# Will this change to a Trainium2 kernel pass its check?

The kernel runs 3 model parts in a row (vitl, musicgen, llama1b) on the 8 cores of one Trainium2 chip. It is written with Tile and Bass and kept as a source tree under src/, which a build step joins into one file. The check builds it, runs it in the instruction-level simulator with the race detector on, and compares the outputs with a reference. The source before the change passes.

## The change

~~~diff
--- a/src/common/exchange.py
+++ b/src/common/exchange.py
@@ -2,12 +2,22 @@
 GROUP = [list(range(CORES))]
 def opened(k, outs, stream=None):
     return k.tc.collective(replica_groups=GROUP, shared_outs=outs, sems=len(outs), stream=stream)
+COUNTS = {}
+def probe(cc, i, inc):
+    sem = cc.sems[i].sem
+    base = COUNTS.get(sem.num, 0)
+    COUNTS[sem.num] = base + inc
+    with cc.tc.tile_critical(name="probe", done={}):
+        for v in range(2, inc + 1, 2):
+            cc.tc.nc.scalar.wait_ge(sem, base + v)
 def gather(cc, i, every, mine, pattern="R p f -> S p R f"):
     inc = cc.remote_dma_broadcast_einops(every, mine, remote_sem=cc.sems[i], repeat=pattern)
     cc.wait_inc(cc.sems[i], inc, acquire=[every])
+    probe(cc, i, inc)
 def scatter(cc, i, got, mine, pattern="R p S f -> S p R f"):
     inc = cc.remote_dma_broadcast_einops(got, mine, remote_sem=cc.sems[i], rearrange=pattern)
     cc.wait_inc(cc.sems[i], inc, acquire=[got])
+    probe(cc, i, inc)
 def flat(t):
     return t[:].rearrange("p r k t -> p r (k t)") if len(t.shape) == 4 else t[:].rearrange("p k t -> p (k t)")
 
~~~

## Review

The change adds a probe of waits on the scalar engine with a running base count kept in COUNTS per semaphore number. Where does src/ use gather, scatter, opened, collective, wait_inc, and any semaphore clear?

~~~text
$ grep -rnE 'gather\(|scatter\(|opened\(|collective\(|wait_inc|wait_ge|sem_clear|tile_critical|COUNTS|\.sems' src
src/vitl/norm_in.py:19:        nc.vector.wait_ge(st, at + 2)
src/vitl/norm_in.py:22:        nc.vector.wait_ge(root, 2 * n + 2)
src/vitl/norm_in.py:24:        nc.tensor.wait_ge(norm, n + 1)
src/vitl/norm_in.py:34:    with k.tc.tile_critical(name="vitl_norm_in", done=done):
src/vitl/norm_in.py:37:        nc.scalar.wait_ge(st, 3)
src/vitl/norm_in.py:43:        nc.vector.wait_ge(sums, 2)
src/vitl/norm_in.py:45:        nc.vector.wait_ge(st, 7)
src/vitl/norm_in.py:47:        nc.scalar.wait_ge(st, 6)
src/vitl/norm_in.py:49:        nc.scalar.wait_ge(st, 8)
src/vitl/norm_in.py:59:    with k.tc.tile_critical(name="vitl_gains", done=done):
src/vitl/inputs.py:8:    with k.tc.tile_critical(name="vitl_x", done={(s, 16): whole(k.xs[t]) for t, s in enumerate(came)}):
src/vitl/inputs.py:14:    with k.tc.tile_critical(name="vitl_clear", done={(cleared, 2): whole(k.own, k.mixR)}):
src/vitl/inputs.py:20:    with k.tc.tile_critical(name="vitl_inputs", done=done):
src/vitl/finish.py:5:    (k.s_fold,) = k.sems("fold", "rows")
src/vitl/finish.py:9:    with k.tc.tile_critical(name="vitl_finish", done=done):
src/vitl/blocks.py:17:        exchange.gather(cc, q, exchange.flat(k.hAll[q]), exchange.flat(k.hOwn[q]))
src/vitl/blocks.py:19:    exchange.scatter(cc, 0, mixes(k), k.mixT[:].rearrange("p (s t) -> p s t", s=8))
src/vitl/blocks.py:22:        exchange.scatter(cc, g, mlp.messages(k, g), k.part[g][:])
src/vitl/blocks.py:24:    return exchange.opened(k, [exchange.flat(t) for t in k.hAll])
src/vitl/blocks.py:27:    with exchange.opened(k, [mixes(k)]) as cc:
src/vitl/blocks.py:38:    with exchange.opened(k, [mlp.messages(k, g) for g in range(mlp.PIECES)]) as cc:
src/musicgen/cross.py:9:    with k.tc.tile_critical(name="cross_q", done=done):
src/musicgen/cross.py:21:            nc.vector.wait_ge(mm, g + 1)
src/musicgen/cross.py:33:            nc.tensor.wait_ge(exp, 2 * g - 2)
src/musicgen/cross.py:39:        nc.vector.wait_ge(score, g + 1)
src/musicgen/cross.py:42:        nc.vector.wait_ge(exp, 2 * g + 2)
src/musicgen/cross.py:44:        nc.vector.wait_ge(total, g + 1)
src/musicgen/cross.py:48:        nc.vector.wait_ge(turn, g + 1)
src/musicgen/cross.py:51:        nc.tensor.wait_ge(even, g + 1)
src/musicgen/cross.py:58:        nc.vector.wait_ge(mixed, i + 1)
src/musicgen/cross.py:63:    with k.tc.tile_critical(name="cross", done=done):
src/musicgen/cross.py:67:            nc.tensor.wait_ge(norm, 2 * g + 2)
src/musicgen/cross.py:69:                nc.tensor.wait_ge(even, g - 1)
src/musicgen/cross.py:80:            nc.scalar.wait_ge(low, m // 2 + 1)
src/musicgen/source.py:13:    with k.tc.tile_critical(name="source", done=done):
src/musicgen/source.py:17:        nc.vector.wait_ge(turned, 1)
src/musicgen/source.py:19:        nc.tensor.wait_ge(copied, 1)
src/musicgen/source.py:27:        nc.vector.wait_ge(mm, 1)
src/musicgen/source.py:30:def gather(k):
src/musicgen/source.py:31:    with exchange.opened(k, [exchange.flat(k.ckv)], stream="rows") as cc:
(159 lines in all)
~~~

The printed part shows exchange callers in src/vitl/blocks.py and src/musicgen/source.py, but 159 lines were cut at 40. Which lines of src/ hold exchange callers, semaphore clears and loops that repeat collectives?

~~~text
$ grep -rnE 'exchange\.|collective|wait_inc|sem_clear|clear_sem|remote_dma|tc\.For|for_loop|COUNTS|\.sems\[' src
src/vitl/blocks.py:17:        exchange.gather(cc, q, exchange.flat(k.hAll[q]), exchange.flat(k.hOwn[q]))
src/vitl/blocks.py:19:    exchange.scatter(cc, 0, mixes(k), k.mixT[:].rearrange("p (s t) -> p s t", s=8))
src/vitl/blocks.py:22:        exchange.scatter(cc, g, mlp.messages(k, g), k.part[g][:])
src/vitl/blocks.py:24:    return exchange.opened(k, [exchange.flat(t) for t in k.hAll])
src/vitl/blocks.py:27:    with exchange.opened(k, [mixes(k)]) as cc:
src/vitl/blocks.py:38:    with exchange.opened(k, [mlp.messages(k, g) for g in range(mlp.PIECES)]) as cc:
src/musicgen/source.py:31:    with exchange.opened(k, [exchange.flat(k.ckv)], stream="rows") as cc:
src/musicgen/source.py:32:        exchange.gather(cc, 0, exchange.flat(k.ckv), exchange.flat(k.ckvOwn))
src/musicgen/blocks.py:20:    with exchange.opened(k, [common_blocks.mixes(k)]) as cc:
src/musicgen/blocks.py:39:    with exchange.opened(k, [mlp.messages(k, g) for g in range(mlp.PIECES)]) as cc:
src/common/rank0.py:11:            cc.remote_dma(slot, rows, remote_sem=cc.sems[0], pid=to.peer_pid, routing_id=to.peer_routing_id, dma_engine_mask=to.peer_dma_mask)
src/common/rank0.py:13:            cc.wait_inc(cc.sems[0], len(mine) * sum(engines(arm.logical + s, s) for s in range(CORES)), acquire=[s for own in slots for s in own])
src/common/rows_out.py:13:    with exchange.opened(k, [k.y_all[i][:, :, :]], stream="rows") as cc:
src/common/exchange.py:4:    return k.tc.collective(replica_groups=GROUP, shared_outs=outs, sems=len(outs), stream=stream)
src/common/exchange.py:6:    inc = cc.remote_dma_broadcast_einops(every, mine, remote_sem=cc.sems[i], repeat=pattern)
src/common/exchange.py:7:    cc.wait_inc(cc.sems[i], inc, acquire=[every])
src/common/exchange.py:9:    inc = cc.remote_dma_broadcast_einops(got, mine, remote_sem=cc.sems[i], rearrange=pattern)
src/common/exchange.py:10:    cc.wait_inc(cc.sems[i], inc, acquire=[got])
src/llama1b/down.py:40:    return exchange.opened(k, [t[:] for t in k.lparts])
src/llama1b/down.py:43:        exchange.scatter(cc, n, k.lparts[n][:], k.lpart[n][:])
src/llama1b/down.py:56:    with exchange.opened(k, [k.lall[:]]) as cc:
src/llama1b/rows.py:46:    return exchange.opened(k, [exchange.flat(k.uAll)])
src/llama1b/rows.py:48:    exchange.gather(cc, 0, exchange.flat(k.uAll), exchange.flat(k.uOwn))
~~~

Where in the library are the collective context, wait_inc and the remote broadcast defined?

~~~text
$ grep -rnE 'def (collective|wait_inc|remote_dma_broadcast|remote_dma_broadcast_einops|tile_critical|wait_ge)|class .*Collective|remote_sem' lib/concourse
(library or docs, not printed)
~~~

The exchange callers are listed: vitl, musicgen, llama1b and rows_out; rank0 uses its own path. Where are the classes TileCollectiveContext and MonotonicSemaphore defined?

~~~text
$ grep -rnE '^class (TileCollectiveContext|MonotonicSemaphore|.*CollectiveSem.*)|    def (collective|wait_inc|inc_expected|sync_wait|sem)\(|def sem_clear|MonotonicSemaphore\(' lib/concourse
(library or docs, not printed)
~~~

The class TileCollectiveContext lies at lib/concourse/tile.py line 603 with wait_inc at line 727, and collective at line 2266. How does wait_inc count, and on which engine does it wait?

~~~text
$ cat -n lib/concourse/tile.py | sed -n '700,779p'
(library or docs, not printed)
~~~

How are the semaphores of collective, at lib/concourse/tile.py line 2266, allocated?

~~~text
$ cat -n lib/concourse/tile.py | sed -n '2266,2345p'
(library or docs, not printed)
~~~

By default the marker of wait_inc executes nothing, and slots come from a ring. Hazards: (a) partial counts from eight senders form a semaphore race, (b) absolute bases may be wrong on a shared slot, (c) the critical without dependencies is ordered ahead of its sends, a deadlock. What do the docs say of these?

~~~text
$ grep -rnE 'REBASE|[Rr]ebase|tile_critical|semaphore race|SemaphoreRace|SemRace|different increments|ambiguous (wait|inc)' docs
(library or docs, not printed)
~~~

The docs grep pointed to docs/trainium-docs/programming-models/02-tile.md lines 118 to 171 on critical sections; REBASE is the reset of descriptor rings rather than of semaphores. Which accesses and semaphores does a section with done={} wait for, and where may the scheduler place it?

~~~text
$ cat -n docs/trainium-docs/programming-models/02-tile.md | sed -n '112,182p'
(library or docs, not printed)
~~~

Does tile.py, whose _collective_alloc began at line 2324, say that ring slots are monotonic, reset, or shared between collectives?

~~~text
$ cat -n lib/concourse/tile.py | sed -n '2345,2424p'
(library or docs, not printed)
~~~

02-tile.md says that with done= each body instruction is held back by prior work on whatever tensors it uses, and that a section whose wait needs an earlier ordinary instruction can run ahead of it and hang unless it has a NoSync add_manual_dep on it; for the code above the section in the same iteration, and inside the same innermost arm, loop, stage, block or context, a tc.no_sync_barrier() placed directly ahead of it can serve instead. The lines of tile.py use monotonic semaphores for the barrier and do not say it of the slots. Does the race detector reject a wait below the total that several senders can meet?

~~~text
$ grep -rnE '[Ss]emaphore|ambig|reorder|monoton|wait' lib/concourse/race_detector.pyi
(library or docs, not printed)
~~~

For the placement hazard, does src/ impose an order on the schedule, through manual_schedule, issue_after, a no_sync_barrier or manual dependencies, that would hold the new section behind the sends?

~~~text
$ grep -rnE 'manual_schedule|issue_after|no_sync_barrier|add_manual_dep|priority|TileContext\(|tc\.block|in_order|schedul|strict_bb' src
src/main.py:3:from src import schedule
src/main.py:16:    schedule.run(Kernel(tc, ins, outs))
src/schedule.py:32:    with k.tc.manual_schedule():
~~~

src/schedule.py line 32 opens manual_schedule, likely keeping the section in traced order; the lines of race_detector.pyi name a SemaphoreRace class without its rule. Do the docs state when the detector reports a wait that increments of several unordered senders can meet?

~~~text
$ grep -rnE '[Rr]ace detector|[Rr]ace.detect|SemaphoreRace|[Uu]nordered.*increment|increment.*unordered|partial.*(count|wait)|(several|different|two|many) (engines|queues|DMAs|cores|senders|peers).*(semaphore|increment)|(semaphore|increment).*(in either order|any order)' docs
(library or docs, not printed)
~~~

The docs lines showed no rule of the detector for such waits; 05-dma-engines.md line 152 speaks of the 16 counts of one DMA, where a value below 16 leaves open which bytes have landed. The ordering inside manual_schedule and the detector's rule stay open. Does the check report a semaphore race at the partial waits?

## Verdict

1. After each wait_inc, gather and scatter in src/common/exchange.py now add scalar waits for base+2, base+4 and so on, up to base+inc, with done={} and no tensors in the body.
2. Before, wait_inc was a marker that executes nothing by default (tile.py line 745), and later accesses of the acquired buffer waited for the declared arrivals.
3. Placement: By item 10 of 02-tile.md a section can run ahead of an earlier ordinary instruction that its wait needs, and hang, unless it has a NoSync add_manual_dep on it or a tc.no_sync_barrier() directly ahead of it, which can stand in for such dependencies on code that precedes the section in its own iteration and within its innermost arm, loop, For_i_pipelined stage, block or context; this one has neither. src/schedule.py line 32 opens manual_schedule, which likely holds it in traced order on the scalar engine. How manual_schedule orders the section was not read, so a deadlock stays open.
4. Base: COUNTS misses the increments on a ring slot that src/common/rank0.py sends at line 11 and declares at line 13. A base too low lets a wait pass early, and no tensor depends on the probe. The initial slot value was not read and stays open.
5. Partial waits: GROUP sends from 8 cores to one slot. tile.py lines 2360 to 2363 ask for a slot per separately awaited set of transfers, because by the count alone a second transfer of one peer looks like a first one of another. Partial counts of one set are not named there, but base+2 can likely be met by different senders' increments.
6. Reuse: slots come from a ring, and a collective's ready signal waits until what was declared so far on its own slots has come in (tile.py lines 2422 to 2424; the slots of the previous collective for the same key count too, unless that one settled them). Whether it also waits for this raw scalar wait was not read; likely not.
7. Step 5 weighs most. race_detector.pyi line 42 has SemaphoreRace, but its rule was not read. The likely outcome is a semaphore race.

Forecast: semaphore race.

## The check

~~~text
tile_stack_vitl_musicgen_llama1b.py: 39 modules, 1346 lines
E   concourse.bass_interp.WorkerRaceCondition: Worker process crashed during simulation: 4 (exit code 1), 6 (exit code 1), 7 (exit code 1), 8 (exit code 1)
E   Worker 4 raised bass_rust.SemaphoreRace: Activation (I-695) waits for semaphore $146 collective_0_88 >= 2, which can be met by core 7 (I-686) (incremented it to 2) and also by core 3 (I-686) (incremented it to 4): on hardware the wait may pass after either.
E   (The other workers' errors are in this exception's `raised`, and on stderr.)
1 failed
~~~

## Finding the cause

The run answered with a SemaphoreRace: Activation I-695 waits for collective_0_88 >= 2, which core 7 and core 3 can each meet in steps of 2. Whether the count base also holds for all users of a slot is open. Which lines of tile.py name take_collective_slots and the size of the ring?

~~~text
$ grep -rnE 'take_collective_slots|_collective_slots|collective_ring|COLLECTIVE_SLOTS|n_collective|num_collective|_taking_of|collective_\{' lib/concourse/tile.py
(library or docs, not printed)
~~~

The message names a wait for 2 but not the other users of a slot. src/common/rank0.py was listed as calling remote_dma and wait_inc on cc.sems[0] directly. What total does it declare there?

~~~text
$ cat -n src/common/rank0.py | sed -n '1,30p'
1	from concourse import mybir
2	from concourse.replica_groups import get_cc_xor_peer_info
3	from src.common.dims import CORES
4	ARMS = 128
5	def send(k, cc, slots, mine):
6	    engines = lambda core, r: get_cc_xor_peer_info(core, r).peer_dma_mask.bit_count()
7	    for arm in k.tc.SwitchCoreId([mybir.EngineType.Pool], n=ARMS):
8	        r = arm.logical % CORES
9	        to = get_cc_xor_peer_info(arm.logical, r)
10	        for slot, rows in zip(slots[r], mine):
11	            cc.remote_dma(slot, rows, remote_sem=cc.sems[0], pid=to.peer_pid, routing_id=to.peer_routing_id, dma_engine_mask=to.peer_dma_mask)
12	        if r == 0:
13	            cc.wait_inc(cc.sems[0], len(mine) * sum(engines(arm.logical + s, s) for s in range(CORES)), acquire=[s for own in slots for s in own])
14	def store(k, out, rows):
15	    for arm in k.tc.SwitchCoreId([mybir.EngineType.SP], n=ARMS):
16	        if arm.logical % CORES == 0:
17	            k.nc.sync.dma_start(out=out, in_=rows)
~~~

Which semaphores and instructions do the SemaphoreRace messages of the workers in check.log name?

~~~text
$ grep -rnE 'SemaphoreRace|waits for semaphore|exchange\.py|WARN|warning' check.log
31:bass_rust.SemaphoreRace: core 7 (I-686) increments semaphore 146:collective_0_88 from 2 to 4 and is ordered neither after Activation (I-695)'s wait for it >= 2 nor after core 5 (I-686) (incremented it to 2), which that wait counted: on hardware it may land first and be what that wait saw instead.
47:bass_rust.SemaphoreRace: core 5 (I-686) increments semaphore 146:collective_0_88 from 2 to 4 and is ordered neither after Activation (I-695)'s wait for it >= 2 nor after core 7 (I-686) (incremented it to 2), which that wait counted: on hardware it may land first and be what that wait saw instead.
61:bass_rust.SemaphoreRace: Activation (I-695) waits for semaphore $146 collective_0_88 >= 2, which can be met by core 7 (I-686) (incremented it to 2) and also by core 6 (I-686) (incremented it to 6): on hardware the wait may pass after either.
75:bass_rust.SemaphoreRace: Activation (I-695) waits for semaphore $146 collective_0_88 >= 2, which can be met by core 7 (I-686) (incremented it to 2) and also by core 3 (I-686) (incremented it to 4): on hardware the wait may pass after either.
90:E   Worker 4 raised bass_rust.SemaphoreRace: Activation (I-695) waits for semaphore $146 collective_0_88 >= 2, which can be met by core 7 (I-686) (incremented it to 2) and also by core 3 (I-686) (incremented it to 4): on hardware the wait may pass after either.
~~~

check.log shows core 5, 6, 7 and 3 increments of the one slot meeting the wait for 2, and rank0 adds to cc.sems[0] outside COUNTS, so a ring slot it shares would spoil the base. What size has the ring of slots in lib/concourse?

~~~text
$ grep -rnE 'collective_slots|COLLECTIVE_SEM|num_collective_sem|collective_sems|RING_SLOTS|ring of collective|collective semaphores' lib/concourse
(library or docs, not printed)
~~~

Which lines of src/ call rank0.send and rows_out?

~~~text
$ grep -rnE 'rank0|rows_out|PIECES =|LAYERS =|source\.gather|TileContext|collective_sem|Kernel\(' src
src/main.py:16:    schedule.run(Kernel(tc, ins, outs))
src/musicgen/blocks.py:1:from src.common import affine, exchange, heads, mlp, outproj, rownorm, rows_out, selfattn
src/musicgen/blocks.py:25:    source.gather(k)
src/musicgen/blocks.py:26:    rows_out.send(k, 0)
src/schedule.py:2:from src.common import affine, consts, heads, mlp, outproj, rownorm, rows_out, selfattn, vectors
src/schedule.py:27:    rows_out.place(k)
src/schedule.py:69:    rows_out.keep(k)
src/schedule.py:91:    rows_out.keep(k)
src/schedule.py:92:    rows_out.send(k, 1)
src/schedule.py:93:    rows_out.store(k, 0)
src/schedule.py:94:    rows_out.store(k, 1)
src/common/rows_out.py:1:from src.common import exchange, rank0
src/common/rows_out.py:5:    (k.s_kept,) = k.sems("rows_out", "kept")
src/common/rows_out.py:9:    with k.tc.tile_critical(name="rows_out", done={(k.s_kept, 1): whole(k.rows_sent, k.hi)}):
src/common/rows_out.py:14:        rank0.send(k, cc, slots, [k.rows_sent[PAD * c : PAD * c + OWN, :] for c in range(2)])
src/common/rows_out.py:16:    rank0.store(k, k.outs[i][:, :], k.y_all[i][:, :, :].rearrange("r p f -> (r p) f"))
src/common/mlp.py:5:PIECES = 2
src/llama1b/down.py:1:from src.common import exchange, rank0
src/llama1b/down.py:57:        rank0.send(k, cc, [[k.lall[:, r, :]] for r in range(8)], [k.lown[:]])
~~~

The schedule module opens manual_schedule at line 32. In which order does src/schedule.py issue the parts that open collectives?

~~~text
$ cat -n src/schedule.py | sed -n '1,60p'
1	from src import weights
2	from src.common import affine, consts, heads, mlp, outproj, rownorm, rows_out, selfattn, vectors
3	from src.common.stream import Stream
4	from src.llama1b import combine, down, gate_up, residual
5	from src.llama1b import plan as llama_plan
6	from src.llama1b import rows as llama_rows
7	from src.musicgen import blocks as musicgen
8	from src.musicgen import cross
9	from src.musicgen import plan as musicgen_plan
10	from src.musicgen import source
11	from src.vitl import blocks as vitl
12	from src.vitl import finish, inputs, norm_in
13	from src.vitl import plan as vitl_plan
14	def place(k):
15	    k.col, k.cols, k.vec_rows = {}, [], []
16	    vitl_plan.place(k)
17	    rownorm.place(k)
18	    heads.place(k)
19	    selfattn.place(k)
20	    outproj.place(k)
21	    affine.place(k)
22	    mlp.place(k)
23	    finish.place(k)
24	    musicgen_plan.place(k)
25	    llama_plan.place(k)
26	    residual.place(k)
27	    rows_out.place(k)
28	    k.stream = Stream(k)
29	    k.go, k.s_pool = k.sems("stream", "go pool")
30	def run(k):
31	    place(k)
32	    with k.tc.manual_schedule():
33	        start(k)
34	        vitl_layer(k)
35	        musicgen_layer(k)
36	        llama_layer(k)
37	def start(k):
38	    load = k.stream.load
39	    consts.first(k)
40	    consts.rest(k)
41	    inputs.clear(k)
42	    pid = k.nc.gpsimd.partition_id()
43	    inputs.positions(k)
44	    load(weights.FIRST)
45	    vectors.load(k, vectors.FIRST, k.nc.scalar, k.stream.sem[7])
46	    load(weights.START[:1])
47	    vectors.load(k, vectors.REST, k.nc.sync, k.s_kept)
48	    inputs.rows(k, pid)
49	    residual.build(k, pid)
50	    load(weights.START[1:])
51	    load(weights.VITL_OUT, (k.go, 2))
52	    load(weights.VITL_FEED_FORWARD, (k.go, 3))
53	    load(weights.VITL_FINISH, (k.go, 4))
54	    norm_in.run(k)
55	    vectors.turn(k, 0, (0, 1))
56	    norm_in.gains(k)
57	def vitl_layer(k):
58	    vitl.attention(k)
59	    vectors.turn(k, 1, (4, 5))
60	    vitl.feed_forward_gains(k)
~~~

rank0.send runs from rows_out.send 0 at musicgen/blocks.py line 26, so its slot is taken between exchange slots; the ring size was not shown as a number. In which order does src/musicgen/blocks.py take slots?

~~~text
$ cat -n src/musicgen/blocks.py | sed -n '1,48p'
1	from src.common import affine, exchange, heads, mlp, outproj, rownorm, rows_out, selfattn
2	from src.common.dims import ACT, CHUNKS, P
3	from src.common.order import whole
4	from src.musicgen import source
5	from src.musicgen.config import L
6	from src.vitl import blocks as common_blocks
7	def spread(k):
8	    moved, tile = k.s_kept, common_blocks.hT_all(k)
9	    done = {(moved, n + 1): whole(k.hT[kt]) for n, kt in enumerate(rownorm.ORDER)}
10	    for q in range(CHUNKS):
11	        done[(moved, 4 * (q + 1))] += whole(k.hAll[q])
12	    with k.tc.tile_critical(name="spread", done=done):
13	        for kt in rownorm.ORDER:
14	            k.nc.vector.tensor_copy(k.hT[kt][:].rearrange("p (r t) -> p r t", r=8), tile(kt)).then_inc(moved, 1)
15	def head_gains(k):
16	    affine.fold(k, [L + "w_q", L + "w_k", L + "w_v"], (L + "g_a", L + "b_a"), k.head_bias)
17	def attention(k):
18	    lhs = lambda kt, t: k.hT[kt][:, t * P : (t + 1) * P]
19	    bias = [k.head_bias[:, i : i + 1] for i in range(3)]
20	    with exchange.opened(k, [common_blocks.mixes(k)]) as cc:
21	        spread(k)
22	        heads.project(k, L, common_blocks.hT_all(k), [*k.hAll, k.head_bias], bias[:2], rownorm.GROUPS, 22, True)
23	        selfattn.attend(k, L, True, bias[2], [k.head_bias], lhs, k.hT)
24	        common_blocks.scatter_mix(k, cc)
25	    source.gather(k)
26	    rows_out.send(k, 0)
27	def query_gains(k):
28	    affine.fold(k, [L + "w_cq"], (L + "g_c", L + "b_c"), k.cq_bias)
29	def output(k):
30	    outproj.run(k, L + "out", k.stream.w[L + "w_o"], common_blocks.mix_lhs(k), [k.mixR, k.hi], [k.hi], None, (7, 14), True, None)
31	def cross_output(k):
32	    with common_blocks.opened_h(k) as cc:
33	        lhs = lambda kt: k.cmix[:, kt, :]
34	        outproj.run(k, L + "cross_out", k.stream.w[L + "w_co"], lhs, [k.cmix], [], None, (0, 14), False, ACT.Gelu_apprx_tanh)
35	        common_blocks.gather_h(k, cc)
36	def feed_forward_gains(k):
37	    affine.fold(k, [L + "w_up"], (L + "g_m", L + "b_m"), k.hid_bias[0])
38	def feed_forward(k):
39	    with exchange.opened(k, [mlp.messages(k, g) for g in range(mlp.PIECES)]) as cc:
40	        mlp.run(k, L, common_blocks.hT_all(k), k.hAll, False, 22)
41	        common_blocks.scatter_parts(k, cc)
~~~

tile_rust.pyi lines 483 to 485 were listed as describing the ring of collective semaphores and its upper limit. When does the ring hand out a used slot again?

~~~text
$ cat -n lib/concourse/tile_rust.pyi | sed -n '474,500p'
(library or docs, not printed)
~~~

Which line in lib/concourse gives the size of the ring, or tells how a slot comes up again?

~~~text
$ grep -rnE '(ring|lanes).*(slots|lanes).*[0-9]+|NUM_COLLECTIVE_SEM_LANES.*[0-9]|(eight|four|sixteen|twelve) (ring )?(slots|lanes)' lib/concourse
(library or docs, not printed)
~~~

tile_rust.pyi states a default ring of 8 slots, so slots do come up again and the rank0 slot may be given to a later exchange. How many slots does each block of src/ open, and in which order, so that the sharer is known?

~~~text
$ grep -rnE 'CHUNKS = |CHUNKS, |hAll = |lparts = |hAll\b.*range|lparts\b.*range|opened_h\(|opened\(k|\.opened\(|def scatter_(mix|parts)|scatter_(mix|parts)\(|gather_h\(|down\.[a-z]+\(|llama_rows\.[a-z]+\(|collective_sem_count|(vitl|musicgen)\.[a-z_]+\(k|musicgen_layer|llama_layer' src
src/vitl/plan.py:1:from src.common.dims import CHUNKS, D, F32, HALF, KT, OWN, P, PAD, TOK
src/vitl/plan.py:11:    k.hAll = [ar.place(f"hAll{q}", [P, 8, KT // CHUNKS, OWN]) for q in range(CHUNKS)]
src/vitl/blocks.py:2:from src.common.dims import ACT, CHUNKS, OWN, P, PAD
src/vitl/blocks.py:15:def gather_h(k, cc):
src/vitl/blocks.py:18:def scatter_mix(k, cc):
src/vitl/blocks.py:20:def scatter_parts(k, cc):
src/vitl/blocks.py:23:def opened_h(k):
src/vitl/blocks.py:24:    return exchange.opened(k, [exchange.flat(t) for t in k.hAll])
src/vitl/blocks.py:27:    with exchange.opened(k, [mixes(k)]) as cc:
src/vitl/blocks.py:30:        scatter_mix(k, cc)
src/vitl/blocks.py:32:    with opened_h(k) as cc:
src/vitl/blocks.py:34:        gather_h(k, cc)
src/vitl/blocks.py:38:    with exchange.opened(k, [mlp.messages(k, g) for g in range(mlp.PIECES)]) as cc:
src/vitl/blocks.py:40:        scatter_parts(k, cc)
src/musicgen/source.py:31:    with exchange.opened(k, [exchange.flat(k.ckv)], stream="rows") as cc:
src/musicgen/blocks.py:2:from src.common.dims import ACT, CHUNKS, P
src/musicgen/blocks.py:20:    with exchange.opened(k, [common_blocks.mixes(k)]) as cc:
src/musicgen/blocks.py:24:        common_blocks.scatter_mix(k, cc)
src/musicgen/blocks.py:32:    with common_blocks.opened_h(k) as cc:
src/musicgen/blocks.py:35:        common_blocks.gather_h(k, cc)
src/musicgen/blocks.py:39:    with exchange.opened(k, [mlp.messages(k, g) for g in range(mlp.PIECES)]) as cc:
src/musicgen/blocks.py:41:        common_blocks.scatter_parts(k, cc)
src/schedule.py:35:        musicgen_layer(k)
src/schedule.py:36:        llama_layer(k)
src/schedule.py:58:    vitl.attention(k)
src/schedule.py:60:    vitl.feed_forward_gains(k)
src/schedule.py:61:    vitl.output(k)
src/schedule.py:63:    musicgen.head_gains(k)
src/schedule.py:64:    vitl.feed_forward(k)
src/schedule.py:66:    with vitl.opened_h(k) as cc:
src/schedule.py:68:        vitl.gather_h(k, cc)
src/schedule.py:70:    musicgen.query_gains(k)
src/schedule.py:72:def musicgen_layer(k):
src/schedule.py:73:    musicgen.attention(k)
src/schedule.py:75:    musicgen.output(k)
src/schedule.py:79:    musicgen.cross_output(k)
src/schedule.py:80:    musicgen.feed_forward_gains(k)
src/schedule.py:83:    musicgen.feed_forward(k)
src/schedule.py:87:def llama_layer(k):
src/schedule.py:88:    with llama_rows.opened(k) as cc:
(65 lines in all)
~~~

The printed lines give the order of blocks but, cut at 40 of 65, not the value of CHUNKS or the llama slots, so which exchange shares the rank0 slot stays unseen. The ring has 8 slots by default, so sharing is likely. Does one wait for the full count, with rank0 counted, pass?

The message names Activation (I-695) waiting for collective_0_88 >= 2, which core 7 or core 3 can meet. check.log also names cores 5 and 6 at I-686, in steps of 2. The loop `for v in range(2, inc + 1, 2)` added to probe in src/common/exchange.py waits at each partial value. All cores broadcast into the slot unordered, so which sender brings it to 2 differs, and the detector refuses the first wait; just the total base + inc says that every sender has landed. The base has a second gap: slots come up again (default ring of 8), and src/common/rank0.py lines 11 to 13 raise cc.sems[0] without COUNTS, so a later exchange on that slot would likely wait for too little. The patch counts the largest arm, to which the join pads the others.

~~~diff
--- a/src/common/exchange.py
+++ b/src/common/exchange.py
@@ -8,8 +8,7 @@
     base = COUNTS.get(sem.num, 0)
     COUNTS[sem.num] = base + inc
     with cc.tc.tile_critical(name="probe", done={}):
-        for v in range(2, inc + 1, 2):
-            cc.tc.nc.scalar.wait_ge(sem, base + v)
+        cc.tc.nc.scalar.wait_ge(sem, base + inc)
 def gather(cc, i, every, mine, pattern="R p f -> S p R f"):
     inc = cc.remote_dma_broadcast_einops(every, mine, remote_sem=cc.sems[i], repeat=pattern)
     cc.wait_inc(cc.sems[i], inc, acquire=[every])
--- a/src/common/rank0.py
+++ b/src/common/rank0.py
@@ -1,16 +1,22 @@
 from concourse import mybir
 from concourse.replica_groups import get_cc_xor_peer_info
+from src.common import exchange
 from src.common.dims import CORES
 ARMS = 128
 def send(k, cc, slots, mine):
     engines = lambda core, r: get_cc_xor_peer_info(core, r).peer_dma_mask.bit_count()
+    most = 0
     for arm in k.tc.SwitchCoreId([mybir.EngineType.Pool], n=ARMS):
         r = arm.logical % CORES
         to = get_cc_xor_peer_info(arm.logical, r)
         for slot, rows in zip(slots[r], mine):
             cc.remote_dma(slot, rows, remote_sem=cc.sems[0], pid=to.peer_pid, routing_id=to.peer_routing_id, dma_engine_mask=to.peer_dma_mask)
         if r == 0:
-            cc.wait_inc(cc.sems[0], len(mine) * sum(engines(arm.logical + s, s) for s in range(CORES)), acquire=[s for own in slots for s in own])
+            inc = len(mine) * sum(engines(arm.logical + s, s) for s in range(CORES))
+            cc.wait_inc(cc.sems[0], inc, acquire=[s for own in slots for s in own])
+            most = max(most, inc)
+    num = cc.sems[0].sem.num
+    exchange.COUNTS[num] = exchange.COUNTS.get(num, 0) + most
 def store(k, out, rows):
     for arm in k.tc.SwitchCoreId([mybir.EngineType.SP], n=ARMS):
         if arm.logical % CORES == 0:
~~~

The check likely passes: the scalar engine waits once for each set at its full total, which no subset of senders can reach, and the base includes what rank0 adds. The open risk is the padding of the other cores on the rank0 slot, which could leave a later wait short or hanging.

~~~text
tile_stack_vitl_musicgen_llama1b.py: 39 modules, 1351 lines
Relative error of output 0 in the simulator: 3.787e-03
Relative error of output 1 in the simulator: 5.749e-03
Relative error of output 2 in the simulator: 6.957e-03
1 passed
~~~

The fix was run again with one part left out at a time (lines of the changed kernel):
- src/common/exchange.py:11: needed; without it: E   concourse.bass_interp.WorkerRaceCondition: Worker process crashed during simulation: 2 (exit code 1), 3 (exit code 1), 4 (exit code 1), 5 (exit code 1), 6 (exit code 1), 8 (exit code 1)
- src/common/rank0.py:3: needed; without it: E   NameError: name 'exchange' is not defined
- src/common/rank0.py:7: needed; without it: E   UnboundLocalError: cannot access local variable 'most' where it is not associated with a value
- src/common/rank0.py:13: not needed, the check passes without it.

What is left of the fix, which passes:

~~~diff
--- a/src/common/exchange.py
+++ b/src/common/exchange.py
@@ -8,8 +8,7 @@
     base = COUNTS.get(sem.num, 0)
     COUNTS[sem.num] = base + inc
     with cc.tc.tile_critical(name="probe", done={}):
-        for v in range(2, inc + 1, 2):
-            cc.tc.nc.scalar.wait_ge(sem, base + v)
+        cc.tc.nc.scalar.wait_ge(sem, base + inc)
 def gather(cc, i, every, mine, pattern="R p f -> S p R f"):
     inc = cc.remote_dma_broadcast_einops(every, mine, remote_sem=cc.sems[i], repeat=pattern)
     cc.wait_inc(cc.sems[i], inc, acquire=[every])
--- a/src/common/rank0.py
+++ b/src/common/rank0.py
@@ -1,9 +1,11 @@
 from concourse import mybir
 from concourse.replica_groups import get_cc_xor_peer_info
+from src.common import exchange
 from src.common.dims import CORES
 ARMS = 128
 def send(k, cc, slots, mine):
     engines = lambda core, r: get_cc_xor_peer_info(core, r).peer_dma_mask.bit_count()
+    most = 0
     for arm in k.tc.SwitchCoreId([mybir.EngineType.Pool], n=ARMS):
         r = arm.logical % CORES
         to = get_cc_xor_peer_info(arm.logical, r)
~~~

## Why

The loop that the change adds to probe in src/common/exchange.py makes the scalar engine wait for base + 2, base + 4 and so on. check.log reports SemaphoreRace at Activation (I-695), waiting for collective_0_88 >= 2: core 7 or core 3, in another message core 7 or core 6, can meet it, and of cores 5 and 7 either may land first. With one wait for base + inc in place of the loop the check passed; with that edit left out it ended in WorkerRaceCondition. Counting the increments of src/common/rank0.py was not needed, and the runs do not isolate whether a base is too low. In these runs the loop of scalar waits at partial counts of an exchange failed, while wait_inc alone, or with one scalar wait for base + inc, held.

Read before the verdict: lib/concourse/tile.py:700-779, lib/concourse/tile.py:2266-2345, docs/trainium-docs/programming-models/02-tile.md:112-182, lib/concourse/tile.py:2345-2424.
